# Will this change to a Trainium2 kernel pass its check?

The kernel runs 3 model parts in a row (persimmon, moonl, qwen317) on the 8 cores of one Trainium2 chip. It is written with Tile and Bass and kept as a source tree under src/, which a build step joins into one file. The check builds it, runs it in the instruction-level simulator with the race detector on, and compares the outputs with a reference. The source before the change passes.

## The change

~~~diff
--- a/src/common/fold.py
+++ b/src/common/fold.py
@@ -11,8 +11,8 @@
         hold(pe, bank.free)
         if bias:
             pe.matmul(bank.f32[:rows, :], bias[0][:, :rows], bias[1][:, cut], start=True, stop=False)
-        for j, tile in enumerate(received):
-            first, ends = not bias and j == 0, j == len(received) - 1
+        for at, (j, tile) in enumerate(received):
+            first, ends = not bias and at == 0, at == len(received) - 1
             last = pe.matmul(bank.f32[:rows, :], adder(job, j, rows), tile[:, cut], start=first, stop=ends)
         full = job.P.tick(last)
         hold(dve, full)
--- a/src/moonl/middle.py
+++ b/src/moonl/middle.py
@@ -8,7 +8,7 @@
     received = [getattr(m, f"recv{t}") for t in HALVES[half]]
     job.touch(x, res)
     hold(job.dve, *job.tail_marks[half])
-    marks, read = fold(job, [r[:, :WIDTH] for r in received], n, WIDTH, banks, x[:n, :], res[:])
+    marks, read = fold(job, [(j, r[:, :WIDTH]) for j, r in enumerate(received)], n, WIDTH, banks, x[:n, :], res[:])
     job.result(received, [read])
     return norm(job, half, res[:], marks, m.middle_normed)
 
--- a/src/moonl/tail.py
+++ b/src/moonl/tail.py
@@ -1,13 +1,15 @@
 from src.common.fold import fold
 from src.common.order import hold
 from src.moonl.config import HALVES, WIDTH, rows
-def rows_out(job, half, banks):
+def rows_out(job, half, banks, only=None):
     m, n = job.mem, rows(half)
     out, res = getattr(m, f"yrows{half}"), getattr(m, f"res2{half}")
-    received = [getattr(m, f"recv{t}")[:, :WIDTH] for t in HALVES[half]]
+    tiles = [t for t in HALVES[half] if only in (None, t)]
+    received = [getattr(m, f"recv{t}") for t in tiles]
+    places = [(t - HALVES[half][0], r[:, :WIDTH]) for t, r in zip(tiles, received)]
     job.touch(res)
-    marks, read = fold(job, received, n, WIDTH, banks, res[:], out[:n, :])
-    job.result([out, *(getattr(m, f"recv{t}") for t in HALVES[half])], [*marks, read])
+    marks, read = fold(job, places, n, WIDTH, banks, res[:], out[:n, :])
+    job.result([out, *received], [*marks, read])
 def pages(job, tiles):
     m = job.mem
     return [(getattr(m, f"leaf{t}"), getattr(m, f"yrows{t // 3}")[16 * (t % 3) : 16 * (t % 3) + 16, :]) for t in tiles]
--- a/src/persimmon/middle.py
+++ b/src/persimmon/middle.py
@@ -15,7 +15,7 @@
     hold(job.pe, job.bias_row_marks[0], job.ones_ready)
     hold(dve, *own)
     bias = m.ones[0:1, :], m.bias_rows[0:1, :]
-    marks, read = fold(job, received, ROWS, WIDTH, banks, rows, res, bias)
+    marks, read = fold(job, list(enumerate(received)), ROWS, WIDTH, banks, rows, res, bias)
     hold(dve, *marks)
     parts = [res[:, 512 * i : 512 * i + 512] for i in range(4)]
     mean, scale, ready = layer_stats(job, parts, EPS, m.room2[:ROWS, :])
--- a/src/persimmon/plan.py
+++ b/src/persimmon/plan.py
@@ -49,7 +49,7 @@
         put(f"relu{i}", (128, 384), F32, 151552 + 1536 * i, (3, 4))
     attend.place(mem, "p_", 173056, (1, 2))
     for i in range(3):
-        put(f"send{i}", (128, 2048), BF16, 181248 + 4096 * i, (1, 11))
+        put(f"send{i}", (128, 2048), BF16, 181248 + 4096 * i, (1, 10))
     put("flipped0", (128, 16, 48), BF16, 193536, (0, 4))
     put("flipped1", (128, 16, 48), BF16, 195072, (0, 4))
     put("rows0", (48, 2048), BF16, 196608, (0, 11))
--- a/src/persimmon/tail.py
+++ b/src/persimmon/tail.py
@@ -9,7 +9,7 @@
     job.touch(res, m.ones, m.bias_rows)
     hold(job.pe, job.bias_row_marks[1], job.ones_ready)
     bias = m.ones[32:33, :], m.bias_rows[32:33, :]
-    marks, read = fold(job, received, ROWS, WIDTH, banks, res, rows, bias)
+    marks, read = fold(job, list(enumerate(received)), ROWS, WIDTH, banks, res, rows, bias)
     job.result([rows, *received], [*marks, read])
     return marks
 def pages(job):
--- a/src/qwen317/finish.py
+++ b/src/qwen317/finish.py
@@ -12,6 +12,6 @@
 def total(job, received, banks):
     m = job.mem
     job.touch(m.x3)
-    marks, read = fold(job, [received], SEQUENCES, WIDTH, banks, m.x3[:], m.y3[:])
-    job.result([m.y3, received], [*marks, read])
+    marks, read = fold(job, [(0, received)], SEQUENCES, WIDTH, banks, m.x3[:], m.y2[:])
+    job.result([m.y2, received], [*marks, read])
 
--- a/src/qwen317/plan.py
+++ b/src/qwen317/plan.py
@@ -20,7 +20,9 @@
     put("turn3", (32, 2, 2, 128), F32, 207200, (8, 11))
     put("pick", (32, 2), F32, 209248, (8, 11))
     put("x3", (16, 2048), BF16, 173056, (11, 11))
+    put("partials3", (128, 2048), BF16, 24576, (11, 11))
     put("h3", (16, 2048), BF16, 122880, (11, 11))
+    put("y2", (16, 2048), BF16, 193536 - 4096, (11, 11))
     put("y3", (16, 2048), BF16, 126976, (11, 11))
     put("h3T", (128, 16, 32), BF16, 131072, (11, 11))
     put("qk3", (32, 2, 128), F32, 132096, (11, 11))
--- a/src/schedule.py
+++ b/src/schedule.py
@@ -1,5 +1,4 @@
 from src.common.attend import advance, finish
-from src.common.warm import keep
 from src.moonl import attention as m_attention
 from src.moonl import config as m_config
 from src.moonl import enter as m_enter
@@ -201,42 +200,45 @@
                 copies, _ = m_mlp.down(job, t, rows, banks, gate_up.ready)
                 job.result([rows], copies)
             x.scatter(narrow(received[t]), narrow(rows))
-    down(4, 3, 0)
+    down(4, 3)
+    with job.section():
+        m_tail.rows_out(job, 1, m.ring(6, 7), only=4)
+    x.stack_rows(narrow(received[5]), m.yrows1[16:32, :])
+    down(0, 1)
+    with job.section():
+        normed = q_enter.pick(job, m.recv5, q_banks)
+    down(2)
     with job.section():
         m_tail.rows_out(job, 1, m.ring(6, 7))
-    x.stack_rows(narrow(received[5]), m.yrows1[16:32, :])
-    down(1, 2)
     x.to_first(m_tail.pages(job, (3, 4)))
     with job.section():
-        normed = q_enter.pick(job, m.recv5, q_banks)
-    with job.section():
+        q_enter.flip(job, normed, flip_bank)
+        q_project.project(job, m.banks[5])
         m_tail.rows_out(job, 0, m.ring(6, 7))
     x.to_first(m_tail.pages(job, range(3)))
     with job.section():
-        keep(job, m.banks[5], 4)
-        q_enter.flip(job, normed, flip_bank)
-        q_project.project(job, m.banks[5])
         scored = q_attend.scores(job, m.banks[6], flip_bank)
         softened = q_attend.soften(job, m.banks[6], scored)
         mixed = q_attend.values(job, m.banks[7], flip_bank, softened)
         q_finish.product(job, mixed, q_banks, m.y3)
-    x.stack_rows(m.recv4[:], m.y3[:])
-    with job.section():
-        q_finish.total(job, m.recv4, q_banks)
+    x.stack_rows(m.partials3[:], m.y3[:])
+    with job.tc.If(job.rank < 1):
+        x.store(job.outs[1], m_tail.pages(job, range(5)), range(5))
+    with job.section():
+        q_finish.total(job, m.partials3, q_banks)
+    with job.tc.If(job.rank < 1):
+        job.sp.dma_start(job.outs[2][:, :], m.y2[:])
 def run(job):
     p_plan.place(job.mem)
     m_plan.place(job.mem)
     q_plan.place(job.mem)
     m, x = job.mem, job.exchange
     gathers = [m.gathered0, m.gathered1, m.tokens0, m.tokens1, m.latent0, m.latent1]
-    pages = numbered(m, "page", range(6)) + numbered(m, "leaf", range(5))
+    pages = numbered(m, "page", range(6)) + numbered(m, "leaf", range(5)) + [m.partials3]
     with job.tc.manual_schedule():
         own, steps = persimmon_opening(job)
         with x.block([t[:] for t in numbered(m, "recv", range(6)) + gathers + pages], sends=35):
             persimmon_attention_up(job, own, steps)
             gate_up = moonl_attention(job, *persimmon_down_moonl_entry(job))
             moonl_down_qwen317(job, gate_up)
-            with job.tc.If(job.rank < 1):
-                x.store(job.outs[1], m_tail.pages(job, range(5)), range(5))
-                job.sp.dma_start(job.outs[2][:, :], m.y3[:])
 
~~~

## Review

The diff moves stores to outs[1] and outs[2] inside moonl_down_qwen317 in src/schedule.py. This look asks which order the calls stand in before the change, and where the exchange block begins and ends.

~~~text
$ cat -n src/schedule.py | sed -n '165,243p'
165	            q_prepare.clear(job, [attention.read])
166	            job.key_marks = [None] * 8
167	            q_prepare.flip_keys(job, range(8), m.ring(2, 3))
168	            own, _ = m_enter.flip(job, 0, m.middle_normed, normed, "moonl_g_m", (m.banks[4], m.banks[5]))
169	        x.gather(m.tokens0[:], own[:])
170	        with job.section():
171	            normed = m_middle.norm_rows(job, 1, m.ring(0, 1))
172	            q_prepare.flip_keys(job, range(8, 16), m.ring(2, 3))
173	        gate_up = m_mlp.GateUp(job)
174	        with job.section():
175	            own, _ = m_enter.flip(job, 1, m.middle_normed, normed, "moonl_g_m", (m.banks[4], m.banks[5]))
176	        x.gather(m.tokens1[:], own[:])
177	        x.to_first(p_tail.pages(job))
178	        with job.tc.If(job.rank < 1):
179	            x.store(job.outs[0], p_tail.pages(job), range(6))
180	        job.act.preload_act_table_set("silu_and_others")
181	        for half in range(2):
182	            with job.section():
183	                full = gate_up.blocks(half, range(m_config.HIDDEN_BLOCKS))
184	                job.result([getattr(m, f"tokens{half}")], [full])
185	                if half:
186	                    q_plan.load_values(job, [full])
187	                    job.act.preload_act_table_set("natural_log_exp_and_others")
188	                else:
189	                    q_plan.load_weights(job, [projected])
190	                    q_prepare.tables(job)
191	    return gate_up
192	def moonl_down_qwen317(job, gate_up):
193	    m, x = job.mem, job.exchange
194	    received = numbered(m, "recv", range(6))
195	    narrow = lambda t: t[:, : m_config.WIDTH]
196	    banks, q_banks, flip_bank = m.ring(0, 1, 2, 3), m.ring(0, 1, 2, 3), m.banks[4]
197	    def down(*tiles):
198	        for t in tiles:
199	            rows = sender(job)(t)
200	            with job.section():
201	                copies, _ = m_mlp.down(job, t, rows, banks, gate_up.ready)
202	                job.result([rows], copies)
203	            x.scatter(narrow(received[t]), narrow(rows))
204	    down(4, 3, 0)
205	    with job.section():
206	        m_tail.rows_out(job, 1, m.ring(6, 7))
207	    x.stack_rows(narrow(received[5]), m.yrows1[16:32, :])
208	    down(1, 2)
209	    x.to_first(m_tail.pages(job, (3, 4)))
210	    with job.section():
211	        normed = q_enter.pick(job, m.recv5, q_banks)
212	    with job.section():
213	        m_tail.rows_out(job, 0, m.ring(6, 7))
214	    x.to_first(m_tail.pages(job, range(3)))
215	    with job.section():
216	        keep(job, m.banks[5], 4)
217	        q_enter.flip(job, normed, flip_bank)
218	        q_project.project(job, m.banks[5])
219	        scored = q_attend.scores(job, m.banks[6], flip_bank)
220	        softened = q_attend.soften(job, m.banks[6], scored)
221	        mixed = q_attend.values(job, m.banks[7], flip_bank, softened)
222	        q_finish.product(job, mixed, q_banks, m.y3)
223	    x.stack_rows(m.recv4[:], m.y3[:])
224	    with job.section():
225	        q_finish.total(job, m.recv4, q_banks)
226	def run(job):
227	    p_plan.place(job.mem)
228	    m_plan.place(job.mem)
229	    q_plan.place(job.mem)
230	    m, x = job.mem, job.exchange
231	    gathers = [m.gathered0, m.gathered1, m.tokens0, m.tokens1, m.latent0, m.latent1]
232	    pages = numbered(m, "page", range(6)) + numbered(m, "leaf", range(5))
233	    with job.tc.manual_schedule():
234	        own, steps = persimmon_opening(job)
235	        with x.block([t[:] for t in numbered(m, "recv", range(6)) + gathers + pages], sends=35):
236	            persimmon_attention_up(job, own, steps)
237	            gate_up = moonl_attention(job, *persimmon_down_moonl_entry(job))
238	            moonl_down_qwen317(job, gate_up)
239	            with job.tc.If(job.rank < 1):
240	                x.store(job.outs[1], m_tail.pages(job, range(5)), range(5))
241	                job.sp.dma_start(job.outs[2][:, :], m.y3[:])
~~~

The order before the change is down(4,3,0), rows_out of half 1, stack_rows into recv5, down(1,2), with both stores last in the exchange block. This look asks how x.block, x.stack_rows, x.to_first and x.store, called in those lines, order arrivals, sends and semaphores.

~~~text
$ cat -n src/common/exchange.py | sed -n '1,80p'
1	from contextlib import contextmanager
2	from concourse import mybir
3	from concourse.replica_groups import get_cc_xor_peer_info
4	CORES = 8
5	ALL = [list(range(CORES))]
6	class Exchange:
7	    def __init__(self, job):
8	        self.job, self.call, self.used = job, None, 0
9	    @contextmanager
10	    def block(self, buffers, sends):
11	        with self.job.tc.collective(replica_groups=ALL, sems=sends, shared_outs=buffers) as self.call:
12	            self.used = 0
13	            yield
14	    def send(self, dst, src, **pattern):
15	        sem = self.call.sems[self.used]
16	        self.used += 1
17	        count = self.call.remote_dma_broadcast_einops(dst, src, remote_sem=sem, **pattern)
18	        self.call.wait_inc(sem, count, acquire=[dst])
19	    def scatter(self, dst, src):
20	        self.send(dst, src, rearrange="R (S i) n -> S (R i) n")
21	    def gather(self, dst, src):
22	        self.send(dst, src, repeat="R p k i -> S p R k i")
23	    def stack_rows(self, dst, src):
24	        self.send(dst, src, repeat="R p n -> S (R p) n")
25	    def to_first(self, pages):
26	        sem = self.call.sems[self.used]
27	        self.used += 1
28	        for arm in self.job.tc.SwitchCoreId([mybir.EngineType.Pool], n=128):
29	            rank = arm.logical % CORES
30	            first = arm.logical - rank
31	            if rank:
32	                peer = get_cc_xor_peer_info(arm.logical, rank)
33	                to = dict(pid=peer.peer_pid, routing_id=peer.peer_routing_id, dma_engine_mask=peer.peer_dma_mask)
34	                for page, rows in pages:
35	                    self.call.remote_dma(page[16 * rank : 16 * rank + 16, :], rows, remote_sem=sem, **to)
36	            else:
37	                masks = [get_cc_xor_peer_info(first + r, r).peer_dma_mask for r in range(1, CORES)]
38	                count = len(pages) * sum(m.bit_count() for m in masks)
39	                self.call.wait_inc(sem, count, acquire=[page[:] for page, _ in pages])
40	    def store(self, out, pages, tiles):
41	        for t, (page, rows) in zip(tiles, pages):
42	            self.job.sp.dma_start(out[128 * t : 128 * t + 16, :], rows)
43	            self.job.sp.dma_start(out[128 * t + 16 : 128 * t + 128, :], page[16:, :])
~~~

Each send takes its own semaphore; lines 14 to 18 show a wait with acquire of the destination, and no handshake with the peer's reader. This look asks which placements in src/moonl/plan.py share bytes with partials3 at 24576 and y2 at 189440.

~~~text
$ grep -rnE 'put\(|def put|place\(' src/moonl/plan.py
15:def place(mem):
17:    put("tokens0", (128, 8, 12, 48), BF16, 24576, (5, 9))
18:    put("tokens1", (128, 8, 12, 32), BF16, 33792, (5, 9))
19:    put("latent0", (128, 8, 4, 48), BF16, 39936, (5, 7))
20:    put("latent1", (128, 8, 4, 32), BF16, 43008, (5, 7))
21:    put("v2", (128, 5, 256), BF16, 45056, (7, 8))
22:    put("krT", (128, 5, 128), BF16, 47616, (7, 8))
23:    put("wq2", (128, 12, 384), BF16, 49152, (1, 7))
24:    put("wkv", (128, 12, 448), BF16, 58368, (1, 7))
25:    put("wlift", (128, 3, 512), BF16, 69120, (1, 7))
26:    put("wgu", (128, 12, 1024), BF16, 73728, (5, 9))
27:    put("wo2", (128, 2, 1536), BF16, 98304, (5, 8))
28:    put("wdn2", (128, 4, 1536), BF16, 139264, (7, 10))
29:    put("qnT", (128, 2, 5, 128), BF16, 151552, (7, 8))
30:    put("knT", (128, 2, 5, 128), BF16, 154112, (7, 8))
31:    put("hid2T", (128, 4, 5, 128), BF16, 151552, (9, 10))
32:    put("res20", (48, 1536), F32, 156672, (8, 11))
33:    put("res21", (32, 1536), F32, 164864, (8, 11))
34:    attend.place(mem, "m_", 173056, (8, 8))
35:    put("own0", (128, 12, 48), BF16, 193536, (5, 10))
36:    put("ownlat0", (128, 4, 48), BF16, 194688, (5, 10))
37:    put("own1", (128, 12, 32), BF16, 195072, (5, 10))
38:    put("ownlat1", (128, 4, 32), BF16, 195840, (5, 10))
39:    put("entry_normed", (48, 1536), BF16, 156672, (6, 7))
40:    put("middle_normed", (48, 1536), BF16, 130048, (8, 9))
41:    put("lat32", (48, 128), F32, 104448, (5, 7))
42:    put("latn", (48, 512), BF16, 104960, (5, 7))
43:    put("room3", (128, 8), F32, 210816, (5, 11))
44:    put("own_angles", (48, 2, 2, 32), BF16, 210848, (1, 7))
45:    put("angles2", (128, 2, 5, 32), BF16, 211104, (1, 7))
46:    put("odd_flag", (128, 1), F32, 211744, (0, 8))
47:    put("qrT", (128, 5, 128), BF16, 122880, (7, 8))
48:    put("wide_angles", (128, 2, 5, 128), BF16, 176896, (5, 7))
49:    put("latp", (128, 3, 5, 128), BF16, 173056, (7, 7))
50:    put("qt", (128, 384), F32, 135424, (7, 7))
51:    put("qx", (128, 384), F32, 136960, (7, 7))
52:    put("qraw", (128, 384), BF16, 138496, (7, 7))
53:    put("yrows0", (48, 1536), BF16, 103424, (10, 11))
54:    put("yrows1", (32, 1536), BF16, 177152, (10, 11))
56:        put(f"leaf{t}", (128, 1536), BF16, 90112 + 3072 * (t - 3) if t > 2 else 139264 + 3072 * t, (10, 11) if t > 2 else (11, 11))
(42 lines in all)
~~~

This look asks what src/qwen317/plan.py, changed by the diff, places at 24576 and near 189440.

~~~text
$ cat -n src/qwen317/plan.py | sed -n '1,70p'
1	import numpy as np
2	from src.common.arena import BF16, F32
3	EIGHT = ("core_a", "core_b", "hbm")
4	SHARDS = {
5	    **{f"qwen317_w_{n}": (None, EIGHT) for n in "qkv"},
6	    **{f"qwen317_{n}_past": (None, EIGHT, None, None) for n in "kv"},
7	    "qwen317_w_o": (EIGHT, None),
8	}
9	VECTORS = ["qwen317_g_a"]
10	def place(mem):
11	    put = mem.place
12	    put("kcache", (128, 16, 512), BF16, 106496, (7, 11))
13	    put("wqkv3", (128, 16, 512), BF16, 57344, (10, 11))
14	    put("wo3", (128, 2, 2048), BF16, 49152, (10, 11))
15	    put("vcache", (128, 16, 4, 128), BF16, 73728, (10, 11))
16	    put("spread_q", (128, 16, 32), BF16, 98304, (9, 11))
17	    put("spread_p", (128, 4, 16, 32), BF16, 99328, (9, 11))
18	    put("gain3", (32, 2, 128), BF16, 206432, (8, 11))
19	    put("angles3", (32, 2, 64), BF16, 206944, (8, 11))
20	    put("turn3", (32, 2, 2, 128), F32, 207200, (8, 11))
21	    put("pick", (32, 2), F32, 209248, (8, 11))
22	    put("x3", (16, 2048), BF16, 173056, (11, 11))
23	    put("h3", (16, 2048), BF16, 122880, (11, 11))
24	    put("y3", (16, 2048), BF16, 126976, (11, 11))
25	    put("h3T", (128, 16, 32), BF16, 131072, (11, 11))
26	    put("qk3", (32, 2, 128), F32, 132096, (11, 11))
27	    put("v3", (32, 128), F32, 133120, (11, 11))
28	    put("turned3", (32, 2, 128), F32, 133632, (11, 11))
29	    put("crossed3", (32, 2, 128), F32, 134656, (11, 11))
30	    put("junk3", (32, 128), F32, 135680, (11, 11))
31	    put("qkr3", (32, 2, 128), BF16, 136192, (11, 11))
32	    put("stats3", (32, 16), F32, 136704, (11, 11))
33	    put("p3", (32, 512), BF16, 136768, (11, 11))
34	    put("mix3", (32, 128), F32, 137792, (11, 11))
35	    put("mixr3", (32, 128), BF16, 138304, (11, 11))
36	    put("mixT3", (128, 32), BF16, 138560, (11, 11))
37	def load_keys(job, parts, after):
38	    m = job.mem
39	    job.touch(m.kcache)
40	    src = job.ins["qwen317_k_past"].rearrange("b o (p j) e -> p (b o) (j e)", j=4)
41	    for i in parts:
42	        job.kcache_marks[i] = job.stream.load(m.kcache[:, 4 * i : 4 * i + 4, :], src[:, 4 * i : 4 * i + 4], after)
43	def load_values(job, after):
44	    m = job.mem
45	    job.touch(m.vcache)
46	    src = job.ins["qwen317_v_past"].rearrange("b o (p j) e -> p (b o) j e", j=4)
47	    job.vcache_marks = [job.stream.load(m.vcache[:, 4 * i : 4 * i + 4], src[:, 4 * i : 4 * i + 4], after) for i in range(4)]
48	def load_weights(job, after):
49	    m, load = job.mem, job.stream.load
50	    job.touch(m.wqkv3, m.wo3)
51	    job.wqkv3_marks = []
52	    for n, at, width in (("q", 0, 256), ("k", 256, 128), ("v", 384, 128)):
53	        w = job.ins[f"qwen317_w_{n}"].rearrange("(k p) c -> p k c", p=128)
54	        job.wqkv3_marks.append(load(m.wqkv3[:, :, at : at + width], w, after))
55	    wo = job.ins["qwen317_w_o"].rearrange("(k p) c -> p k c", p=128)
56	    job.wo3_mark = load(m.wo3[:], wo, after)
57	def load_small(job, after):
58	    m, ins, load = job.mem, job.ins, job.stream.load
59	    job.touch(m.gain3, m.angles3, m.pick)
60	    job.small3_marks = []
61	    for j, n in enumerate(("g_qn", "g_kn")):
62	        g = ins[f"qwen317_{n}"].rearrange("(o c) -> o c", o=1).broadcast_to([32, 128])
63	        job.small3_marks.append(load(m.gain3[:, j, :], g, after))
64	    for j, n in enumerate(("cos", "sin")):
65	        job.small3_marks.append(load(m.angles3[:, j, :], ins[f"qwen317_{n}"].broadcast_to([32, 64]), after))
66	    pick = job.nc.inline_tensor((np.arange(32)[:, None] % 2 == np.arange(2)[None, :]).astype(np.float32), name="pick")
67	    job.small3_marks.append(load(m.pick[:], pick[:, :], after))
~~~

The plans show tokens0 at 24576 with phases (5, 9), under partials3 (11, 11), and no tile of these two files at 189440. This look asks, from the import of src.common.arena in that plan, what mem.place makes of offsets and phase pairs.

~~~text
$ cat -n src/common/arena.py | sed -n '1,70p'
1	from concourse import mybir
2	from src.common.order import Ring
3	F32, BF16 = mybir.dt.float32, mybir.dt.bfloat16
4	SIZE = {F32: 4, BF16: 2}
5	BASE = 16512
6	BYTES = 212736
7	class Bank:
8	    def __init__(self, pair, half):
9	        self.pair = pair
10	        self.f32 = pair[:, 512 * half : 512 * half + 512]
11	        self.b16 = self.f32.bitcast(BF16)
12	        self.free = None
13	class Arena:
14	    def __init__(self, nc):
15	        self.nc, self.placed, self.mem = nc, [], {}
16	        self.slab = nc.alloc_sbuf_tensor("slab", [128, BYTES], mybir.dt.uint8)
17	        self.pairs = [nc.alloc_psum_tensor(f"pair{i}", [128, 1024], F32) for i in range(4)]
18	        self.banks = [Bank(self.pairs[i // 2], i % 2) for i in range(8)]
19	    def place(self, name, shape, dtype, at, phases):
20	        size = SIZE[dtype]
21	        for n in shape[1:]:
22	            size *= n
23	        assert at % 32 == 0 and at + size <= BYTES, (name, at, size)
24	        for other, lo, hi, first, last in self.placed:
25	            apart = at >= hi or lo >= at + size or phases[0] > last or first > phases[1]
26	            assert apart, f"{name} at {at}+{size} meets {other} at {lo}..{hi}"
27	        self.placed.append((name, at, at + size, *phases))
28	        self.mem[name] = self.nc.alloc_sbuf_tensor_at(name, list(shape), dtype, offset=BASE + at)
29	        return self.mem[name]
30	    def __getattr__(self, name):
31	        return self.__dict__["mem"][name]
32	    def ring(self, *numbers):
33	        return Ring(self.banks[i] for i in numbers)
~~~

The diff shortens send0 to send2 in src/persimmon/plan.py to phases (1, 10), and y2 starts at 193536 minus 4096. This look asks which persimmon tiles lie near 24576 and 189440, and which code names the send tiles or y3.

~~~text
$ grep -rnE 'put\(|def sender|sender\(|send\{|send[0-9]|\.y3|def touch|def result' src
src/qwen317/plan.py:12:    put("kcache", (128, 16, 512), BF16, 106496, (7, 11))
src/qwen317/plan.py:13:    put("wqkv3", (128, 16, 512), BF16, 57344, (10, 11))
src/qwen317/plan.py:14:    put("wo3", (128, 2, 2048), BF16, 49152, (10, 11))
src/qwen317/plan.py:15:    put("vcache", (128, 16, 4, 128), BF16, 73728, (10, 11))
src/qwen317/plan.py:16:    put("spread_q", (128, 16, 32), BF16, 98304, (9, 11))
src/qwen317/plan.py:17:    put("spread_p", (128, 4, 16, 32), BF16, 99328, (9, 11))
src/qwen317/plan.py:18:    put("gain3", (32, 2, 128), BF16, 206432, (8, 11))
src/qwen317/plan.py:19:    put("angles3", (32, 2, 64), BF16, 206944, (8, 11))
src/qwen317/plan.py:20:    put("turn3", (32, 2, 2, 128), F32, 207200, (8, 11))
src/qwen317/plan.py:21:    put("pick", (32, 2), F32, 209248, (8, 11))
src/qwen317/plan.py:22:    put("x3", (16, 2048), BF16, 173056, (11, 11))
src/qwen317/plan.py:23:    put("h3", (16, 2048), BF16, 122880, (11, 11))
src/qwen317/plan.py:24:    put("y3", (16, 2048), BF16, 126976, (11, 11))
src/qwen317/plan.py:25:    put("h3T", (128, 16, 32), BF16, 131072, (11, 11))
src/qwen317/plan.py:26:    put("qk3", (32, 2, 128), F32, 132096, (11, 11))
src/qwen317/plan.py:27:    put("v3", (32, 128), F32, 133120, (11, 11))
src/qwen317/plan.py:28:    put("turned3", (32, 2, 128), F32, 133632, (11, 11))
src/qwen317/plan.py:29:    put("crossed3", (32, 2, 128), F32, 134656, (11, 11))
src/qwen317/plan.py:30:    put("junk3", (32, 128), F32, 135680, (11, 11))
src/qwen317/plan.py:31:    put("qkr3", (32, 2, 128), BF16, 136192, (11, 11))
src/qwen317/plan.py:32:    put("stats3", (32, 16), F32, 136704, (11, 11))
src/qwen317/plan.py:33:    put("p3", (32, 512), BF16, 136768, (11, 11))
src/qwen317/plan.py:34:    put("mix3", (32, 128), F32, 137792, (11, 11))
src/qwen317/plan.py:35:    put("mixr3", (32, 128), BF16, 138304, (11, 11))
src/qwen317/plan.py:36:    put("mixT3", (128, 32), BF16, 138560, (11, 11))
src/qwen317/finish.py:11:    job.result([m.y3], copies)
src/qwen317/finish.py:15:    marks, read = fold(job, [received], SEQUENCES, WIDTH, banks, m.x3[:], m.y3[:])
src/qwen317/finish.py:16:    job.result([m.y3, received], [*marks, read])
src/moonl/plan.py:17:    put("tokens0", (128, 8, 12, 48), BF16, 24576, (5, 9))
src/moonl/plan.py:18:    put("tokens1", (128, 8, 12, 32), BF16, 33792, (5, 9))
src/moonl/plan.py:19:    put("latent0", (128, 8, 4, 48), BF16, 39936, (5, 7))
src/moonl/plan.py:20:    put("latent1", (128, 8, 4, 32), BF16, 43008, (5, 7))
src/moonl/plan.py:21:    put("v2", (128, 5, 256), BF16, 45056, (7, 8))
src/moonl/plan.py:22:    put("krT", (128, 5, 128), BF16, 47616, (7, 8))
src/moonl/plan.py:23:    put("wq2", (128, 12, 384), BF16, 49152, (1, 7))
src/moonl/plan.py:24:    put("wkv", (128, 12, 448), BF16, 58368, (1, 7))
src/moonl/plan.py:25:    put("wlift", (128, 3, 512), BF16, 69120, (1, 7))
src/moonl/plan.py:26:    put("wgu", (128, 12, 1024), BF16, 73728, (5, 9))
src/moonl/plan.py:27:    put("wo2", (128, 2, 1536), BF16, 98304, (5, 8))
src/moonl/plan.py:28:    put("wdn2", (128, 4, 1536), BF16, 139264, (7, 10))
(129 lines in all)
~~~

The arena asserts a start on 32 bytes, an end within BYTES and disjoint phases for overlapping bytes; the grep was cut before the send tiles, so their neighbours and users stay open. This look asks where touch, result, section and sender are defined, and who places or uses send tiles.

~~~text
$ grep -rnE 'def (touch|result|section|sender|adder|hold|tick|keep|rows|free)\b|send\{|"send|HALVES =|\.own_|class (Job|Ring|Stream)|"recv|recv\{|mem\.send' src
src/moonl/config.py:5:HALVES = ((0, 1, 2), (3, 4))
src/moonl/config.py:8:def rows(half):
src/moonl/tail.py:7:    received = [getattr(m, f"recv{t}")[:, :WIDTH] for t in HALVES[half]]
src/moonl/tail.py:10:    job.result([out, *(getattr(m, f"recv{t}") for t in HALVES[half])], [*marks, read])
src/moonl/plan.py:62:    job.touch(m.wq2, m.wkv, m.wlift, m.angles2, m.own_angles, m.odd_flag)
src/moonl/plan.py:79:            job.angle2_marks.append(load(m.own_angles[at : at + 16, half, j, :], own))
src/moonl/enter.py:28:    job.touch(own, m.wkv, lat, room, spin, m.own_angles, bank.pair)
src/moonl/enter.py:38:    cos, sin = m.own_angles[:n, half, 0, :], m.own_angles[:n, half, 1, :]
src/moonl/middle.py:8:    received = [getattr(m, f"recv{t}") for t in HALVES[half]]
src/schedule.py:25:def sender(job):
src/schedule.py:26:    return lambda tile: getattr(job.mem, f"send{tile % 3}")
src/schedule.py:58:    received = numbered(m, "recv", range(6))
src/schedule.py:94:    received = numbered(m, "recv", range(6))
src/schedule.py:152:    received = numbered(m, "recv", range(5))
src/schedule.py:194:    received = numbered(m, "recv", range(6))
src/schedule.py:235:        with x.block([t[:] for t in numbered(m, "recv", range(6)) + gathers + pages], sends=35):
src/common/warm.py:2:def keep(job, bank, n):
src/common/stream.py:2:class Stream:
src/common/tables.py:24:def adder(job, tile, rows):
src/common/order.py:8:    def tick(self, inst):
src/common/order.py:12:def hold(engine, *marks):
src/common/order.py:16:class Ring:
src/common/job.py:6:class Job:
src/common/job.py:19:    def section(self):
src/common/job.py:27:    def touch(self, *tensors):
src/common/job.py:32:    def result(self, tensors, marks):
src/persimmon/config.py:5:HALVES = ((0, 1, 2), (3, 4, 5))
src/persimmon/tail.py:8:    received = [getattr(m, f"recv{t}") for t in HALVES[half]]
src/persimmon/plan.py:19:        put(f"recv{i}", (128, 2048), BF16, 4096 * i, (1, 11))
src/persimmon/plan.py:52:        put(f"send{i}", (128, 2048), BF16, 181248 + 4096 * i, (1, 11))
src/persimmon/middle.py:13:    received = [getattr(m, f"recv{3 * half + j}") for j in range(3)]
~~~

The grep showed Job.section at line 19, touch at 27 and result at 32 of src/common/job.py, and send{tile % 3} as sender. This look asks what these three do to order the second rows_out after the stack_rows transfer that reads yrows1.

~~~text
$ cat -n src/common/job.py | sed -n '1,60p'
1	from contextlib import contextmanager
2	from src.common.arena import Arena
3	from src.common.exchange import Exchange
4	from src.common.order import Clock, hold
5	from src.common.stream import Stream
6	class Job:
7	    def __init__(self, tc, ins, outs):
8	        self.tc, self.nc, self.ins, self.outs = tc, tc.nc, ins, outs
9	        nc = tc.nc
10	        self.pe, self.dve, self.act, self.pool, self.sp = nc.tensor, nc.vector, nc.scalar, nc.gpsimd, nc.sync
11	        self.P, self.V, self.A, self.G = (Clock(tc, f"{n}_count") for n in ("pe", "dve", "act", "pool"))
12	        self.mem = Arena(nc)
13	        self.early, self.late = tc.alloc_semaphore("section_open"), tc.alloc_semaphore("section_result")
14	        self.stream = Stream(self, depth=12)
15	        self.exchange = Exchange(self)
16	        self.rank, self.rank_on_act = self.sp.partition_id(), self.act.partition_id()
17	        self.done, self.results = None, []
18	    @contextmanager
19	    def section(self):
20	        self.done, self.results = {(self.early, 1): [], (self.late, 1): []}, []
21	        with self.tc.tile_critical(done=self.done):
22	            self.pe.nop().then_inc(self.early, 1)
23	            yield
24	            hold(self.pool, *self.results)
25	            self.pool.nop().then_inc(self.late, 1)
26	        self.done = None
27	    def touch(self, *tensors):
28	        listed = self.done[self.early, 1]
29	        for t in tensors:
30	            if all(t.name != x.name for x in listed):
31	                listed.append(t[:])
32	    def result(self, tensors, marks):
33	        self.done[self.late, 1] += [t[:] for t in tensors]
34	        self.results += marks
~~~

The printed grep lists hold and tick in src/common/order.py and fold is changed in src/common/fold.py. This look asks which waits fold places on the receives, on residuals and on the output tile that it writes.

~~~text
$ cat -n src/common/fold.py | sed -n '1,40p'
1	from concourse import mybir
2	from src.common.order import hold
3	from src.common.tables import adder
4	Op = mybir.AluOpType
5	def fold(job, received, rows, width, banks, base, out, bias=None):
6	    pe, dve, marks = job.pe, job.dve, []
7	    job.touch(job.mem.table16)
8	    for n in range(width // 512):
9	        bank, cut = banks.next(), slice(512 * n, 512 * n + 512)
10	        job.touch(bank.pair)
11	        hold(pe, bank.free)
12	        if bias:
13	            pe.matmul(bank.f32[:rows, :], bias[0][:, :rows], bias[1][:, cut], start=True, stop=False)
14	        for j, tile in enumerate(received):
15	            first, ends = not bias and j == 0, j == len(received) - 1
16	            last = pe.matmul(bank.f32[:rows, :], adder(job, j, rows), tile[:, cut], start=first, stop=ends)
17	        full = job.P.tick(last)
18	        hold(dve, full)
19	        bank.free = job.V.tick(dve.tensor_tensor(out[:, cut], bank.f32[:rows, :], base[:, cut], Op.add))
20	        marks.append(bank.free)
21	    return marks, full
~~~

Section hands tile_critical a done dictionary on the early and late semaphores, to which touch and result add tiles; fold orders PE and DVE by ticks, and lists no output in touch, so waiting on the yrows1 transfer rests on tile_critical, still open. Since the diff moves pick ahead of down(2), this look asks which tiles and banks pick leaves for flip.

~~~text
$ cat -n src/qwen317/enter.py | sed -n '1,60p'
1	from concourse import mybir
2	from src.common.norms import inverse_root
3	from src.common.order import hold
4	from src.common.tables import column
5	from src.qwen317.config import BLOCKS, EPS, GROUP, SEQUENCES, SOURCE, WIDTH
6	Op, Act = mybir.AluOpType, mybir.ActivationFunctionType
7	def pick(job, stacked, banks):
8	    m, pe, act, dve, n = job.mem, job.pe, job.act, job.dve, SEQUENCES
9	    job.touch(m.x3, m.h3, m.stats3, m.table16)
10	    copies = []
11	    for i in range(3):
12	        bank, cut = banks.next(), slice(512 * i, 512 * i + 512)
13	        job.touch(bank.pair)
14	        hold(pe, bank.free)
15	        chosen = job.ident[:, n * SOURCE : n * SOURCE + n]
16	        read = job.P.tick(pe.matmul(bank.f32[:n, :], chosen, stacked[:, cut], start=True, stop=True))
17	        hold(dve, read)
18	        bank.free = job.V.tick(dve.tensor_copy(m.x3[:, cut], bank.f32[:n, :]))
19	        copies.append(bank.free)
20	        if i == 0:
21	            bank.free = job.V.tick(dve.tensor_copy(m.x3[:, 1536:], bank.f32[:n, :]))
22	            copies.append(bank.free)
23	    hold(act, *copies)
24	    squared = job.A.tick(act.activation(m.h3[:], m.x3[:], Act.Square, accum_out=m.stats3[:n, 0:1]))
25	    scaled = inverse_root(job, m.stats3[:n, 1:2], m.stats3[:n, 0:1], 1.0 / WIDTH, EPS, squared)
26	    hold(dve, scaled)
27	    job.result([stacked], [read])
28	    return job.V.tick(dve.tensor_scalar(m.h3[:], m.x3[:], m.stats3[:n, 1:2], None, Op.mult))
29	def flip(job, normed, bank):
30	    m, pe, dve, n = job.mem, job.pe, job.dve, SEQUENCES
31	    job.touch(m.h3, m.h3T, m.table16, m.vec_cols, bank.pair)
32	    hold(pe, normed, bank.free)
33	    for k in range(BLOCKS):
34	        last = pe.transpose(bank.b16[:, n * k : n * k + n], m.h3[:, 128 * k : 128 * k + 128], job.ident[:n, :n])
35	    hold(dve, job.P.tick(last))
36	    at = job.vec_first["qwen317_g_a"]
37	    gain = m.vec_cols[:, at : at + BLOCKS].unsqueeze(2).broadcast_to([128, BLOCKS, n])
38	    src = bank.b16[:, : n * BLOCKS].rearrange("p (k i) -> p k i", k=BLOCKS)
39	    for g in range(GROUP):
40	        dst = m.h3T[:].rearrange("p k (b g) -> p k b g", g=GROUP)[:, :, :, g]
41	        bank.free = job.h3_ready = job.V.tick(dve.tensor_tensor(dst, src, gain, Op.mult))
~~~

How tile_critical, called at line 21 of src/common/job.py, waits for transfers that still read a tile is open. This look asks where the docs name tile_critical, shared_outs or a definition of wait_inc.

~~~text
$ grep -rnE 'tile_critical|def wait_inc|shared_outs' docs
(library or docs, not printed)
~~~

pick copies into x3 at 173056 and writes h3 at 122880 from it, and flip holds its mark; the rules of tile_critical stay open. Since the diff cuts project and scores into separate sections, this look asks which tiles, holds and banks scores, soften and values list for themselves.

~~~text
$ grep -rnE 'touch\(|result\(|^def |^    hold\(|qkr3|_ready' src/qwen317/attend.py
7:def spread(job, dst, src):
11:def scores(job, bank, flip_bank):
13:    job.touch(m.qkr3, m.spread_q, m.kcache, m.junk3, m.stats3, m.table16, bank.pair, flip_bank.pair)
15:    hold(pe, job.qk3_ready, flip_bank.free)
16:    flipped = job.P.tick(pe.transpose(flip_bank.b16[:, :ROWS], m.qkr3[:, 0, :], job.ident[:ROWS, :ROWS]))
17:    hold(dve, flipped, job.cleared)
19:    hold(dve, job.qk3_ready)
20:    product = job.V.tick(dve.tensor_tensor(m.junk3[:], m.qkr3[:, 0, :], m.qkr3[:, 1, :], Op.mult))
21:    hold(dve, product)
23:    hold(pe, flip_bank.free, bank.free, *job.key_marks)
27:def soften(job, bank, scored):
30:    job.touch(m.p3, m.stats3)
31:    hold(dve, scored, job.new_score)
33:    hold(dve, last)
35:    hold(act, last)
38:    hold(dve, new)
40:    hold(dve, last)
43:def values(job, bank, flip_bank, softened):
45:    job.touch(m.p3, m.spread_p, m.vcache, m.mix3, m.mixr3, m.mixT3, m.v3, m.stats3, m.table16, bank.pair, flip_bank.pair)
47:    hold(pe, softened, flip_bank.free)
52:    hold(dve, flipped, job.cleared)
55:    hold(pe, flip_bank.free, bank.free, *job.vcache_marks)
62:    hold(dve, full, job.inverse3)
64:    hold(dve, bank.free)
66:    hold(pe, ready, flip_bank.free)
68:    hold(dve, flipped)
~~~

src/qwen317/attend.py lines 13, 30 and 45 list qkr3, junk3, stats3, v3 and the banks within scores, soften and values, and lines 15 and 19 hold qk3_ready, so the section cut keeps its listed tiles and marks. The transfer guard for yrows1 stays open, since tile_critical's rules were not read. Does the changed kernel pass?

## Verdict

1. The change folds tile 4 alone to send yrows1 rows 16 to 31 early, moves pick before down(2), splits the section from flip to product, receives into partials3 and writes the total to y2.
2. Values: the place 1 keeps adder(job, 1, rows), and start now follows the position in the list. Rows 0 to 15 get the later full fold; recv4 and res21 are not altered by fold.
3. partials3 shares 24576 with tokens0 (5, 9). exchange.py 14 to 18 has no handshake, but a peer's product follows its PE fold of recv0 to recv2, which needs this core's down sends, after gate_up. This is closed by that chain.
4. y2 covers 189440 to 193536 in rows 0 to 15, the bytes of send2 there (send1 starts at 185344, send2 at 181248 + 8192). The total waits for partials3, after recv2 was consumed everywhere. Placement is legal with phases (1, 10).
5. recv5 arrives after recv4 of all cores; its earlier reader is likely the persimmon tail, before down.
6. The second rows_out overwrites yrows1 while stack_rows may read it. This weighs most: result lists yrows1, and the old total likewise overwrote y3 after sending it; tile_critical likely waits. This stays open and is judged safe.
7. pick, flip and attend hold marks and touch their tiles. Send count is unchanged at 35, and the order is equal on all cores, so no cycle.

Forecast: passes.

## The check

~~~text
tile_stack_persimmon_moonl_qwen317.py: 39 modules, 1825 lines
Relative error of output 0 in the simulator: 3.856e-03
Relative error of output 1 in the simulator: 5.331e-03
Relative error of output 2 in the simulator: 5.075e-03
1 passed
~~~

## What the pass rests on

The check passed, with relative errors of 3.856e-03, 5.331e-03 and 5.075e-03, so the changed kernel passes. Its second rows_out of half 1 now reads recv4 after down(2). With the partial sums received in recv4 again, are they ordered after that second read?

The separate tile partials3 keeps the stacked y3 rows of the peers away from recv4, which the second rows_out of half 1 still reads after down(2). A peer needs this core's recv2 transfer for its product, and that transfer leaves in down(2), before the second read; to_first for tiles 3 and 4 then informs rank 0 alone. With recv4 as destination, no transfer orders the write of another peer after the PE read of recv4, so the race detector should report a data race there.

~~~diff
--- a/src/schedule.py
+++ b/src/schedule.py
@@ -221,11 +221,11 @@
         softened = q_attend.soften(job, m.banks[6], scored)
         mixed = q_attend.values(job, m.banks[7], flip_bank, softened)
         q_finish.product(job, mixed, q_banks, m.y3)
-    x.stack_rows(m.partials3[:], m.y3[:])
+    x.stack_rows(m.recv4[:], m.y3[:])
     with job.tc.If(job.rank < 1):
         x.store(job.outs[1], m_tail.pages(job, range(5)), range(5))
     with job.section():
-        q_finish.total(job, m.partials3, q_banks)
+        q_finish.total(job, m.recv4, q_banks)
     with job.tc.If(job.rank < 1):
         job.sp.dma_start(job.outs[2][:, :], m.y2[:])
 def run(job):
@@ -234,7 +234,7 @@
     q_plan.place(job.mem)
     m, x = job.mem, job.exchange
     gathers = [m.gathered0, m.gathered1, m.tokens0, m.tokens1, m.latent0, m.latent1]
-    pages = numbered(m, "page", range(6)) + numbered(m, "leaf", range(5)) + [m.partials3]
+    pages = numbered(m, "page", range(6)) + numbered(m, "leaf", range(5))
     with job.tc.manual_schedule():
         own, steps = persimmon_opening(job)
         with x.block([t[:] for t in numbered(m, "recv", range(6)) + gathers + pages], sends=35):
~~~

Data race: the build should succeed, and the run should stop with a RaceCondition between a peer's transfer of y3 into recv4 and the PE matmul of the second rows_out of half 1 that reads recv4.

~~~text
tile_stack_persimmon_moonl_qwen317.py: 39 modules, 1825 lines
E   concourse.bass_interp.WorkerRaceCondition: Worker process crashed during simulation: 1 (exit code 1), 2 (exit code 1), 3 (exit code 1), 4 (exit code 1), 5 (exit code 1), 6 (exit code 1), 7 (exit code 1), 8 (exit code 1)
E   Worker 1 raised bass_rust.RaceCondition: Multi-core race on timed_kernel/recv4_107: prior op issued by core 0, current op issued by core 6 (detected on core 0)
E   WRITE(timed_kernel/recv4_107) without proper synchronization with prior op READ(timed_kernel/recv4_107) which is core 0 PE instruction #1756, but this WRITE is only synchronized with core 0 PE instructions through #1754.
E   Prior Instruction I-5911 :  PE Matmult out=[dt.float32@pair3_set:[[1024, 32], [1, 512]]] in=[dt.bfloat16@timed_kernel/recv4_107_set:[[2048, 128], [1, 512]], dt.bfloat16@timed_kernel/table16_164_set+320:[[560, 128], [1, 32]]] start_tensor_calc=False stop_tensor_calc=True tile_size=(128, 32) tile_position=(0, 0)  update:S[pe_count]++1 layer=timed_kernel
E   Current Instruction I-6820 :  PL RemoteDMABroadcastHostgenTriggerAnt wait:S[DMAHOSTGEN0_88]>=192 out=[dt.bfloat16@timed_kernel/recv4_107_set:[[2048, 128], [1, 2048]]] in=[dt.bfloat16@timed_kernel/y3_238_set:[[2048, 16], [1, 2048]]] contiguous_bytes=4096 remote_sem=120 remote_sem_name=collective_1_88 local_sem_update=SyncUpdate(sync_type='semaphore', id=162, ant_name='DMAHOSTGEN3_88', update_mode='sem-add-imm', update_value=16, update_reg=None) src_stride_d=0 src_stride_i=262144 src_stride_j=0 dst_stride_s=4194304 dst_stride_i=262144 dst_stride_j=0 dim_i=16 dim_j=1 dst_shared=False cce=0 cce_dtype=0 replica_group_size=8 port_peer_only=False  layer=timed_kernel
E   Prior READ AP: PhysicalAccessPattern(ap=[[2048, 128], [1, 512]], offset=0, dtype=dt.bfloat16, dynamic_ap_info=None, memref='timed_kernel/recv4_107', memsetref='timed_kernel/recv4_107_set', shape_register=None, bass_ap=None)
E   Current WRITE AP: PhysicalAccessPattern(ap=[[2048, 16], [1, 2048]], offset=196608, dtype=dt.bfloat16, dynamic_ap_info=None, memref='timed_kernel/recv4_107', memsetref='timed_kernel/recv4_107_set', shape_register=None, bass_ap=None)
E   Shadow view of prior READ:964
E   Shadow view of current WRITE:915
E   Prior Instruction Traceback:
E     File "test_sim_stack_persimmon_moonl_qwen317.py", line 1161, in test_tile_stack_persimmon_moonl_qwen317
E       _rtest()
E     File "test_sim_stack_persimmon_moonl_qwen317.py", line 867, in test_tile_stack_persimmon_moonl_qwen317
E       _ret = tile_stack_persimmon_moonl_qwen317_kernel(tc, ins, outs)
E     File "src/main.py:9, in tile_stack_persimmon_moonl_qwen317_kernel
E       schedule__run(common_job__Job(tc, ins, outs))
E     File "src/schedule.py:243, in schedule__run
E       schedule__moonl_down_qwen317(job, gate_up)
E     File "src/schedule.py:212, in schedule__moonl_down_qwen317
E       moonl_tail__rows_out(job, 1, m.ring(6, 7))
E     File "src/moonl/tail.py:11, in moonl_tail__rows_out
E       marks, read = common_fold__fold(job, places, n, moonl_config__WIDTH, banks, res[:], out[:n, :])
E     File "src/common/fold.py:16, in common_fold__fold
E       last = pe.matmul(bank.f32[:rows, :], common_tables__adder(job, j, rows), tile[:, cut], start=first, stop=ends)
E   Current Instruction Traceback:
E     File "test_sim_stack_persimmon_moonl_qwen317.py", line 1161, in test_tile_stack_persimmon_moonl_qwen317
E       _rtest()
E     File "test_sim_stack_persimmon_moonl_qwen317.py", line 867, in test_tile_stack_persimmon_moonl_qwen317
E       _ret = tile_stack_persimmon_moonl_qwen317_kernel(tc, ins, outs)
E     File "src/main.py:9, in tile_stack_persimmon_moonl_qwen317_kernel
E       schedule__run(common_job__Job(tc, ins, outs))
E     File "src/schedule.py:243, in schedule__run
E       schedule__moonl_down_qwen317(job, gate_up)
E     File "src/schedule.py:224, in schedule__moonl_down_qwen317
E       x.stack_rows(m.recv4[:], m.y3[:])
E     File "src/common/exchange.py:24, in stack_rows
E       self.send(dst, src, repeat="R p n -> S (R p) n")
E     File "src/common/exchange.py:17, in send
E       count = self.call.remote_dma_broadcast_einops(dst, src, remote_sem=sem, **pattern)
E     File "concourse/tile.py", line 989, in remote_dma_broadcast_einops
E     File "concourse/bass.py", line 830, in remote_dma_broadcast_einops
E   (The other workers' errors are in this exception's `raised`, and on stderr.)
1 failed
~~~

## Why

The changed src/schedule.py folds tiles 3 and 4 of half 1 after down(2), and that second rows_out still reads recv4. The peers' y3 rows now land in partials3, so their transfer does not touch recv4, and the check passed. With recv4 again as destination and as the total's source, the race detector raised RaceCondition: the write from core 6 was ordered with core 0's PE instructions through #1754, while a matmul of the second rows_out that reads recv4 is #1756. The runs do not isolate y2, the early pick, the moved stores, or what orders the second write of yrows1 after its stack_rows transfer. In these runs, stacking y3 into recv4 held with the last rows_out of half 1 before down(1, 2) and raced with one after down(2); with that late fold, a separate partials3 held.

Read before the verdict: src/schedule.py:165-243, src/common/exchange.py:1-80, src/qwen317/plan.py:1-70, src/common/arena.py:1-70, src/common/job.py:1-60, src/common/fold.py:1-40, src/qwen317/enter.py:1-60.
